# Will this change to a Trainium2 kernel pass its check?

The kernel runs 3 model parts in a row (vith, minicpm2, bitnet) on the 8 cores of one Trainium2 chip. It is written with Tile and Bass and kept as a source tree under src/, which a build step joins into one file. The check builds it, runs it in the instruction-level simulator with the race detector on, and compares the outputs with a reference. The source before the change passes.

## The change

~~~diff
--- a/src/minicpm2/attention.py
+++ b/src/minicpm2/attention.py
@@ -23,8 +23,8 @@
             mm = nc.tensor.matmul(ps[:, lo:], lhsT=sb["m_v"][0:rows, c, :], rhs=sb[f"m_pt{n}"][0:rows, j, c, lo:], start=c == 0, stop=c == last)
         done = k.pe.mark(mm)
         def take():
-            wait(nc.vector, k.pe, done)
-            return k.dve, k.dve.mark(nc.vector.tensor_copy(sb[f"m_mix{2 if j == 2 else '01'}{n}"][row : row + DIM, :], ps))
+            wait(nc.scalar, k.pe, done)
+            return k.act, k.act.mark(nc.scalar.copy(sb[f"m_mix{2 if j == 2 else '01'}{n}"][row : row + DIM, :], ps))
         return take
     return go
 def run(k, part, heads=range(HEADS)):
@@ -42,8 +42,8 @@
     banks, names = attention.used_banks(units), [f"m_pt{n}", "m_p", "m_stat"]
     k.finish(
         pe=[*banks, *names, *(["m_q01"] if set(heads) - {2} else []), *(["m_kq"] if set(heads) - {1} else []), *(["m_k2"] if set(heads) - {0} else []), "m_v", "ident", "causal"],
-        act=[*banks, *names],
-        dve=[*banks, *names, *[f"m_mix{m}{n}" for m in ("01", "2") if set(heads) & ({0, 1} if m == "01" else {2})]],
+        act=[*banks, *names, *[f"m_mix{m}{n}" for m in ("01", "2") if set(heads) & ({0, 1} if m == "01" else {2})]],
+        dve=[*banks, *names, *([f"m_mix2{n}"] if 2 in heads else [])],
     )
     yield
 
--- a/src/vith/attention.py
+++ b/src/vith/attention.py
@@ -13,9 +13,9 @@
             mm = pe.matmul(ps, lhsT=sb["v_v"][:, c, j * DIM : (j + 1) * DIM], rhs=sb[f"v_pt{n}"][:, j, c, :], start=c == 0, stop=c == 3)
         done = k.pe.mark(mm)
         def take():
-            wait(k.nc.vector, k.pe, done)
-            mixed[n] = k.dve.mark(k.nc.vector.tensor_copy(sb[f"v_mix{n}"][:, j, :], ps))
-            return k.dve, mixed[n]
+            wait(k.nc.scalar, k.pe, done)
+            mixed[n] = k.act.mark(k.nc.scalar.copy(sb[f"v_mix{n}"][:, j, :], ps))
+            return k.act, mixed[n]
         return take
     return go
 def run(k, mixed):
@@ -28,6 +28,6 @@
             mixes[len(units) - 1] = _mix(k, part, j, mixed)
     yield from attention.run(k, units, k.sb["v_p"], k.sb["v_stat"], mixes, by_act=lambda u: u % 2 == 0)
     used, names = attention.used_banks(units), ["v_pt0", "v_pt1", "v_p", "v_stat"]
-    k.finish(pe=[*used, *names, "v_q", "v_k", "v_v", "ident"], act=[*used, *names], dve=[*used, *names, "v_mix0", "v_mix1"])
+    k.finish(pe=[*used, *names, "v_q", "v_k", "v_v", "ident"], act=[*used, *names, "v_mix0", "v_mix1"], dve=[*used, *names])
     yield
 
--- a/src/vith/oproj.py
+++ b/src/vith/oproj.py
@@ -5,7 +5,7 @@
 def run(k, part, banks=PRODUCTS, mixed=None):
     sb, n = k.sb, part.name
     if mixed is not None:
-        wait(k.nc.tensor, k.dve, mixed[n])
+        wait(k.nc.tensor, k.act, mixed[n])
     yield from partial.project(
         k, part, sb[f"v_part{n}"][:], range(TILES),
         lambda s, m: sb["v_wo"][:, s, m * 128 : (m + 1) * 128], lambda s: sb[f"v_mix{n}"][:, s, :],
~~~

## Review

The change moves the copies that drain the mix matmuls from nc.vector to nc.scalar in src/minicpm2/attention.py and src/vith/attention.py, and retargets one wait in src/vith/oproj.py. What does the whole of the minicpm2 attention file hold, including the finish lists for act and dve?

~~~text
$ cat -n src/minicpm2/attention.py | sed -n '1,60p'
1	from src.common import attention
2	from src.common.section import wait
3	from src.minicpm2.config import DIM, HEADS, PART_TILES, TILE_SIZES, TILE_STARTS
4	def _operands(sb, j):
5	    if j == 0:
6	        return sb["m_q01"][0:64, :], sb["m_kq"][0:64, :]
7	    return (sb["m_q01"] if j == 1 else sb["m_kq"])[64:128, :], sb["m_k2"][64:128, :]
8	def _score(k, j, at, rows):
9	    sb, pe, end = k.sb, k.nc.tensor, at + rows
10	    q, key = _operands(sb, j)
11	    def go(ps):
12	        pe.matmul(ps, lhsT=q[:, at:end], rhs=key[:, 0:end], start=True, stop=False)
13	        return pe.matmul(ps[:, at:end], lhsT=sb["ident"][0:rows, 0:rows], rhs=sb["causal"][0:rows, 0:rows], start=False, stop=True)
14	    return go
15	def _mix(k, part, j):
16	    sb, nc, n = k.sb, k.nc, part.name
17	    row = 64 if j == 1 else 0
18	    def go(bank):
19	        ps = k.bank(bank, DIM, part.count, row0=row)
20	        last = PART_TILES[n][-1]
21	        for c in range(last + 1):
22	            rows, lo = TILE_SIZES[c], max(0, TILE_STARTS[c] - part.first)
23	            mm = nc.tensor.matmul(ps[:, lo:], lhsT=sb["m_v"][0:rows, c, :], rhs=sb[f"m_pt{n}"][0:rows, j, c, lo:], start=c == 0, stop=c == last)
24	        done = k.pe.mark(mm)
25	        def take():
26	            wait(nc.vector, k.pe, done)
27	            return k.dve, k.dve.mark(nc.vector.tensor_copy(sb[f"m_mix{2 if j == 2 else '01'}{n}"][row : row + DIM, :], ps))
28	        return take
29	    return go
30	def run(k, part, heads=range(HEADS)):
31	    sb, n = k.sb, part.name
32	    units, mixes = [], {}
33	    for j in heads:
34	        for i in PART_TILES[n]:
35	            at, rows = TILE_STARTS[i], TILE_SIZES[i]
36	            store = sb[f"m_pt{n}"][:, j, 0 : i + 1, at - part.first : at - part.first + rows]
37	            units.append(attention.Unit(rows, at + rows, _score(k, j, at, rows), TILE_STARTS[0 : i + 1], store))
38	        mixes[len(units) - 1] = _mix(k, part, j)
39	    if 2 in heads:
40	        k.dve.mark(k.nc.vector.memset(sb[f"m_mix2{n}"][64:128, :], 0.0))
41	    yield from attention.run(k, units, sb["m_p"], sb["m_stat"], mixes, by_act=lambda u: u % 2 == 0)
42	    banks, names = attention.used_banks(units), [f"m_pt{n}", "m_p", "m_stat"]
43	    k.finish(
44	        pe=[*banks, *names, *(["m_q01"] if set(heads) - {2} else []), *(["m_kq"] if set(heads) - {1} else []), *(["m_k2"] if set(heads) - {0} else []), "m_v", "ident", "causal"],
45	        act=[*banks, *names],
46	        dve=[*banks, *names, *[f"m_mix{m}{n}" for m in ("01", "2") if set(heads) & ({0, 1} if m == "01" else {2})]],
47	    )
48	    yield
~~~

The file shows the take closure at lines 25-27 on nc.vector, a memset of m_mix2 rows 64 to 128 on nc.vector at line 40, and finish lists at lines 43-47. Which lines in src/ name the mix tiles m_mix and v_mix, or the mixed dictionary, as readers, writers, placements or waits?

~~~text
$ grep -rnE '_mix|mixed' src
src/minicpm2/plan.py:52:        (f"m_mix01{_n}", (128, _p.count), BF16, _attn[0], _oproj),
src/minicpm2/plan.py:53:        (f"m_mix2{_n}", (128, _p.count), BF16, _attn[0], _oproj),
src/minicpm2/attention.py:15:def _mix(k, part, j):
src/minicpm2/attention.py:27:            return k.dve, k.dve.mark(nc.vector.tensor_copy(sb[f"m_mix{2 if j == 2 else '01'}{n}"][row : row + DIM, :], ps))
src/minicpm2/attention.py:38:        mixes[len(units) - 1] = _mix(k, part, j)
src/minicpm2/attention.py:40:        k.dve.mark(k.nc.vector.memset(sb[f"m_mix2{n}"][64:128, :], 0.0))
src/minicpm2/attention.py:46:        dve=[*banks, *names, *[f"m_mix{m}{n}" for m in ("01", "2") if set(heads) & ({0, 1} if m == "01" else {2})]],
src/minicpm2/oproj.py:6:    w, mix = (sb["m_wo01"], sb["m_wo2"]), (sb[f"m_mix01{n}"], sb[f"m_mix2{n}"])
src/minicpm2/oproj.py:10:        2, banks, ["m_wo01", "m_wo2", f"m_mix01{n}", f"m_mix2{n}"],
src/schedule.py:1:from src.bitnet import cache as b_cache, down as b_down, mix as b_mix, mlp as b_mlp, norms as b_norms, oproj as b_oproj, qkv as b_qkv, rope as b_rope, scores as b_scores, tables as b_tables
src/schedule.py:34:    mixed = {}
src/schedule.py:35:    weave(k, "v_attn", v_attention.run(k, mixed), (stream.beside(10), 0, 1), (warm(k, banks.SUM, 10, 1), 0, 1), (by(3, v_oproj.run(k, V0, mixed=mixed)), 7, 1))
src/schedule.py:97:    weave(k, "b_mix", b_mix.run(k))
src/schedule.py:98:    b_mix.share(k)
src/common/attention.py:54:    def take_mixes():
src/common/attention.py:65:        take_mixes()
src/common/attention.py:73:    take_mixes()
src/vith/plan.py:37:        (f"v_mix{_n}", (DIM, HEADS, _p.count), BF16, "v_attn", "v_attn"),
src/vith/attention.py:8:def _mix(k, part, j, mixed):
src/vith/attention.py:17:            mixed[n] = k.dve.mark(k.nc.vector.tensor_copy(sb[f"v_mix{n}"][:, j, :], ps))
src/vith/attention.py:18:            return k.dve, mixed[n]
src/vith/attention.py:21:def run(k, mixed):
src/vith/attention.py:28:            mixes[len(units) - 1] = _mix(k, part, j, mixed)
src/vith/attention.py:31:    k.finish(pe=[*used, *names, "v_q", "v_k", "v_v", "ident"], act=[*used, *names], dve=[*used, *names, "v_mix0", "v_mix1"])
src/vith/oproj.py:5:def run(k, part, banks=PRODUCTS, mixed=None):
src/vith/oproj.py:7:    if mixed is not None:
src/vith/oproj.py:8:        wait(k.nc.tensor, k.dve, mixed[n])
src/vith/oproj.py:11:        lambda s, m: sb["v_wo"][:, s, m * 128 : (m + 1) * 128], lambda s: sb[f"v_mix{n}"][:, s, :],
src/vith/oproj.py:12:        HEADS, banks, ["v_wo", f"v_mix{n}"],
src/bitnet/mix.py:20:    k.dve.mark(dve.tensor_tensor(by_pair(sb["b_mix"][:]), columns(out), new, op=ALU.add))
src/bitnet/mix.py:21:    k.finish(pe=[*B_MIX, "b_v", "b_pt", "b_pn", "ones"], dve=[*B_MIX, "b_mnew", "b_t", "b_mix"])
src/bitnet/mix.py:24:    exchange.gather(k, k.sb["b_hall"][:], k.sb["b_mix"][:].rearrange("p t n -> p (t n)"))
src/bitnet/plan.py:40:    ("b_mix", (128, HEADS, MINE), BF16, "b_attn", "b_oproj"),
~~~

The list gives the plan rows for m_mix and v_mix, the readers in the two oproj files, and take_mixes in src/common/attention.py. How does src/common/attention.py call the take closures, and which waits does it place on the returned counter?

~~~text
$ cat -n src/common/attention.py | sed -n '1,80p'
1	from src.common import banks
2	from src.common.hw import ALU, FN, X
3	from src.common.section import wait
4	RING = 3
5	def used_banks(units):
6	    return (*banks.SCORES[: len(units)], *banks.TURNS[: len(units)])
7	class Unit:
8	    def __init__(self, rows, keys, score, starts, store):
9	        self.rows, self.keys, self.score, self.starts, self.store = rows, keys, score, starts, store
10	def run(k, units, p_ring, stat, mixes, by_act):
11	    pe, dve, act = k.nc.tensor, k.nc.vector, k.nc.scalar
12	    n = len(units)
13	    scored, peaked, exped, normed, turned, stored = ({} for _ in range(6))
14	    free = {}
15	    ident = k.sb["ident"]
16	    def score(u):
17	        unit = units[u]
18	        if u - 3 in exped:
19	            wait(pe, k.act, exped[u - 3])
20	        scored[u] = k.pe.mark(unit.score(k.bank(banks.SCORES[u % 3], unit.rows, unit.keys)))
21	    def peak(u):
22	        unit, st = units[u], stat[0 : units[u].rows, u, :]
23	        ps = k.bank(banks.SCORES[u % 3], unit.rows, unit.keys)
24	        wait(dve, k.pe, scored[u])
25	        peaked[u] = k.dve.mark(dve.reduce_max(st[:, 0:1], ps, axis=X, negate=True))
26	        wait(act, k.dve, peaked[u])
27	        if u - RING in turned:
28	            wait(act, k.pe, turned[u - RING])
29	        p = p_ring[0 : unit.rows, u % RING, 0 : unit.keys]
30	        exped[u] = k.act.mark(act.activation(p, ps, FN.Exp, bias=st[:, 0:1], accum_out=st[:, 1:2]))
31	    def turn(u):
32	        unit, st = units[u], stat[0 : units[u].rows, u, :]
33	        p = p_ring[0 : unit.rows, u % RING, :]
34	        wait(dve, k.act, exped[u])
35	        wait(dve, k.dve, k.dve.mark(dve.reciprocal(st[:, 2:3], st[:, 1:2])))
36	        normed[u] = k.dve.mark(dve.tensor_scalar(p[:, 0 : unit.keys], p[:, 0 : unit.keys], st[:, 2:3], None, op0=ALU.mult))
37	        if u % 2 in free:
38	            wait(pe, *free[u % 2])
39	        wait(pe, k.dve, normed[u])
40	        ps = k.bank16(banks.TURNS[u % 2], 128, len(unit.starts) * unit.rows)
41	        for c, at in enumerate(unit.starts):
42	            tr = pe.transpose(ps[:, c * unit.rows : (c + 1) * unit.rows], p[:, at : at + 128], ident[0 : unit.rows, 0 : unit.rows])
43	        turned[u] = k.pe.mark(tr)
44	    def store(u):
45	        unit = units[u]
46	        src = k.bank16(banks.TURNS[u % 2], 128, len(unit.starts) * unit.rows).rearrange("p (c n) -> p c n", n=unit.rows)
47	        line, engine, copy = (k.act, act, act.copy) if by_act(u) else (k.dve, dve, dve.tensor_copy)
48	        wait(engine, k.pe, turned[u])
49	        stored[u] = free[u % 2] = (line, line.mark(copy(unit.store, src)))
50	    def mix(u):
51	        for v in range(max(0, u - 1), u + 1):
52	            wait(pe, *stored[v])
53	        pending.append((u % 2, mixes[u](banks.TURNS[u % 2])))
54	    def take_mixes():
55	        while pending:
56	            slot, take = pending.pop()
57	            free[slot] = take()
58	    pending = []
59	    score(0)
60	    for step in range(n + 2):
61	        if step + 1 < n:
62	            score(step + 1)
63	        if step < n:
64	            peak(step)
65	        take_mixes()
66	        yield
67	        if 0 <= step - 1 < n:
68	            turn(step - 1)
69	        if 0 <= step - 2 < n:
70	            store(step - 2)
71	            if step - 2 in mixes:
72	                mix(step - 2)
73	    take_mixes()
~~~

The run function takes each mix through take_mixes at lines 54-57, stores the returned pair in free and waits on it at line 38; exp at line 30 precedes take_mixes. It is not yet shown how counts work. How do Line, wait, Lines, section and weave in src/common/section.py count, rotate and order?

~~~text
$ cat -n src/common/section.py | sed -n '1,60p'
1	from contextlib import contextmanager
2	SETS = 3
3	class Line:
4	    def __init__(self, tc, name):
5	        self.sem, self.count = tc.alloc_semaphore(name), 0
6	    def mark(self, inst):
7	        inst.then_inc(self.sem, 1)
8	        self.count += 1
9	        return self.count
10	def wait(engine, line, count):
11	    if count:
12	        engine.wait_ge(line.sem, count)
13	class Lines:
14	    def __init__(self, tc):
15	        self.sets = [{n: Line(tc, f"{n}{i}") for n in ("pe", "act", "dve", "pool")} for i in range(SETS)]
16	        self.turn = 0
17	    def next(self):
18	        self.turn += 1
19	        lines = self.sets[self.turn % SETS]
20	        for line in lines.values():
21	            line.count = 0
22	        return lines
23	@contextmanager
24	def section(k, name):
25	    lines = k.lines.next()
26	    k.pe, k.act, k.dve, k.pool = (lines[n] for n in ("pe", "act", "dve", "pool"))
27	    k.done = {}
28	    with k.tc.tile_critical(name=name, done=k.done):
29	        yield
30	        for line in lines.values():
31	            if line.count:
32	                k.done.setdefault((line.sem, line.count), [])
33	def weave(k, name, main, *others):
34	    with section(k, name):
35	        for i, _ in enumerate(main):
36	            for stage, first, every in others:
37	                if i >= first and (i - first) % every == 0:
38	                    next(stage, None)
39	        for stage, _, _ in others:
40	            for _ in stage:
41	                pass
~~~

What does src/vith/attention.py hold in full, including unit order and the place of the last mark kept in mixed?

~~~text
$ cat -n src/vith/attention.py | sed -n '1,40p'
1	from src.common import attention
2	from src.common.hw import TOKENS
3	from src.common.parts import HALVES
4	from src.common.section import wait
5	from src.vith.config import DIM, HEADS
6	def _score(k, j, at):
7	    return lambda ps: k.nc.tensor.matmul(ps, lhsT=k.sb["v_q"][:, j, at : at + 128], rhs=k.sb["v_k"][:, j, :], start=True, stop=True)
8	def _mix(k, part, j, mixed):
9	    sb, pe, n = k.sb, k.nc.tensor, part.name
10	    def go(bank):
11	        ps = k.bank(bank, DIM, part.count)
12	        for c in range(4):
13	            mm = pe.matmul(ps, lhsT=sb["v_v"][:, c, j * DIM : (j + 1) * DIM], rhs=sb[f"v_pt{n}"][:, j, c, :], start=c == 0, stop=c == 3)
14	        done = k.pe.mark(mm)
15	        def take():
16	            wait(k.nc.vector, k.pe, done)
17	            mixed[n] = k.dve.mark(k.nc.vector.tensor_copy(sb[f"v_mix{n}"][:, j, :], ps))
18	            return k.dve, mixed[n]
19	        return take
20	    return go
21	def run(k, mixed):
22	    units, mixes = [], {}
23	    for part in HALVES:
24	        for j in range(HEADS):
25	            for i in range(2):
26	                store = k.sb[f"v_pt{part.name}"][:, j, :, i * 128 : (i + 1) * 128]
27	                units.append(attention.Unit(128, TOKENS, _score(k, j, part.first + i * 128), range(0, TOKENS, 128), store))
28	            mixes[len(units) - 1] = _mix(k, part, j, mixed)
29	    yield from attention.run(k, units, k.sb["v_p"], k.sb["v_stat"], mixes, by_act=lambda u: u % 2 == 0)
30	    used, names = attention.used_banks(units), ["v_pt0", "v_pt1", "v_p", "v_stat"]
31	    k.finish(pe=[*used, *names, "v_q", "v_k", "v_v", "ident"], act=[*used, *names], dve=[*used, *names, "v_mix0", "v_mix1"])
32	    yield
~~~

The mixed grep placed the weave of v_attn with v_oproj at src/schedule.py line 35. In what order does src/schedule.py run the minicpm2 attention, the output projections and the sections near them?

~~~text
$ cat -n src/schedule.py | sed -n '1,80p'
1	from src.bitnet import cache as b_cache, down as b_down, mix as b_mix, mlp as b_mlp, norms as b_norms, oproj as b_oproj, qkv as b_qkv, rope as b_rope, scores as b_scores, tables as b_tables
2	from src.common import banks, consts, vectors
3	from src.common.matmul import by, warm
4	from src.common.parts import A, B, C, V0, V1
5	from src.common.section import weave
6	from src.minicpm2 import attention as m_attention, mlp as m_mlp, norms as m_norms, oproj as m_oproj, output as m_output, qkv as m_qkv, tables as m_tables
7	from src.vith import attention as v_attention, embed, mlp as v_mlp, norms as v_norms, oproj as v_oproj, output as v_output, qkv as v_qkv
8	STAGES = ["start", "v_qkv", "v_attn", "v_mlp", "m_ab", "m_c", "b_attn", "b_oproj", "b_mlp", "tail", "end"]
9	def _start(k, stream):
10	    embed.load(k)
11	    embed.load_vectors(k)
12	    weave(k, "vectors_clear", vectors.clear(k))
13	    consts.build(k)
14	    stream.now(3)
15	    vectors.load(k)
16	    weave(k, "embed", embed.turn(k))
17	    for half in (V0, V1):
18	        weave(k, f"v_first{half.name}", v_norms.first(k, half))
19	        v_norms.share(k, half)
20	    m_tables.load(k, k.nc.sync)
21	    b_tables.load(k, k.nc.sync)
22	    m_tables.build(k)
23	    weave(k, "vectors", vectors.turn(k, 3))
24	    for half in (V0, V1):
25	        weave(k, f"v_bias{half.name}", v_norms.add_bias(k, half, "vith_b_o"))
26	    weave(k, "warm_start", warm(k, 3, 1, 8))
27	def _vith(k, stream):
28	    k.stage = "v_qkv"
29	    weave(k, "v_qkv0", v_qkv.run(k, V0), (stream.beside(6), 0, 1))
30	    weave(k, "v_qkv1", v_qkv.run(k, V1), (stream.beside(5), 0, 1))
31	    weave(k, "m_tables", m_tables.turn(k))
32	    weave(k, "b_tables", b_tables.build(k))
33	    k.stage = "v_attn"
34	    mixed = {}
35	    weave(k, "v_attn", v_attention.run(k, mixed), (stream.beside(10), 0, 1), (warm(k, banks.SUM, 10, 1), 0, 1), (by(3, v_oproj.run(k, V0, mixed=mixed)), 7, 1))
36	    v_oproj.share(k, V0)
37	    weave(k, "v_oproj1", v_oproj.run(k, V1, banks=banks.HIGH))
38	    v_oproj.share(k, V1)
39	    weave(k, "v_norm0", v_norms.second(k, V0))
40	    v_norms.share(k, V0)
41	    keys = [(lo, min(60, lo + 8), (5, 6, 3, 4)[i % 4], i % 2 == 0) for i, lo in enumerate(range(0, 60, 8))]
42	    weave(k, "v_norm1", b_cache.turns(k, keys), (v_norms.second(k, V1), 2, 1), (m_mlp.clear(k), 7, 1))
43	    v_norms.share(k, V1)
44	    k.stage = "v_mlp"
45	    weave(k, "v_up0", v_mlp.up(k, V0), (stream.beside(3), 0, 1))
46	    weave(k, "v_down0", v_mlp.down(k, V0))
47	    v_oproj.share(k, V0)
48	    weave(k, "v_up1", v_mlp.up(k, V1, banks=banks.HIGH[:2]))
49	    weave(k, "v_down1", v_mlp.down(k, V1, every=5), (_v0_to_m(k), 1, 1), (stream.beside(3), 0, 1))
50	    m_norms.share(k, A)
51	    m_norms.share(k, B)
52	    v_oproj.share(k, V1)
53	def _v0_to_m(k):
54	    yield from v_output.finish(k, V0)
55	    for part in (A, B):
56	        yield from m_norms.first(k, part, k.dve.count)
57	def _v1_to_m(k):
58	    yield from v_output.finish(k, V1)
59	    yield from m_norms.first(k, C, k.dve.count)
60	def _minicpm2(k, stream):
61	    k.stage = "m_ab"
62	    weave(k, "m_qkva", warm(k, 3, 1, 8), (m_qkv.run(k, A), 0, 1), (m_norms.keep_input(k, A), 0, 1))
63	    weave(k, "m_attna", m_attention.run(k, A), (m_qkv.run(k, B), 0, 1), (stream.beside(8, 2), 0, 1), (v_output.turn(k, V0, (2, 2)), 0, 1))
64	    v_output.store(k, V0)
65	    weave(k, "m_oproja", m_oproj.run(k, A))
66	    m_oproj.share(k, A)
67	    weave(k, "m_firstc", _v1_to_m(k), (m_norms.keep_input(k, B), 3, 1))
68	    m_norms.share(k, C)
69	    weave(k, "m_attnb01", m_attention.run(k, B, (0, 1)), (m_norms.second(k, A), 3, 1), (m_norms.keep_input(k, C), 1, 1), (warm(k, 0, 6, 2), 0, 1))
70	    m_norms.share(k, A)
71	    weave(k, "v_rows1", v_output.turn(k, V1, banks.TURNS))
72	    v_output.store(k, V1)
73	    weave(k, "m_gatea", m_mlp.gate_up(k, A, every=12, lag=1), (m_attention.run(k, B, (2,)), 0, 1), (stream.beside(6, 2), 0, 1))
74	    weave(k, "m_downa", m_mlp.down(k, A))
75	    m_oproj.share(k, A)
76	    weave(k, "m_oprojb", m_oproj.run(k, B, banks=banks.HIGH))
77	    m_oproj.share(k, B)
78	    weave(k, "m_qkvc", m_qkv.run(k, C), (stream.beside(5, 2), 0, 1))
79	    k.stage = "m_c"
80	    weave(k, "b_first", _a_to_bitnet(k), (warm(k, 0, 2, 2), 0, 1))
~~~

The schedule shows v_attn at line 35 woven with v_oproj, and m_attention in weaves at lines 63, 69 and 73. Open hazards are: v_mix0 read before its act copy; free pair on act; m_mix2 shared by dve and act; finish lists; waits in woven stages that leaned on dve order. Section lines 26-32 put lines into k.done with an empty list, and k.finish is called by the stages; the definition has not been seen. Where in src/ are finish, bank, bank16 and done defined or used, apart from calls?

~~~text
$ grep -rnE 'def (finish|bank|bank16|named|warm|by|pipeline|stage)\b|\.done\b|\.count\b' src
src/minicpm2/output.py:10:def finish(k, part, half=None):
src/minicpm2/mlp.py:10:    each = min(hi - lo, 512 // part.count // 2 * 2)
src/minicpm2/mlp.py:13:        (128, part.count, [[(sb[w][:, t, at : at + 128], h[:, :, t, :]) for t in range(TILES)] for at in HID_STARTS[m : m + each]])
src/minicpm2/mlp.py:16:    size, gated, multiplied = each * part.count, {}, {}
src/minicpm2/plan.py:51:        (f"m_pt{_n}", (128, HEADS, max(PART_TILES[_n]) + 1, _p.count), BF16, *_attn),
src/minicpm2/plan.py:52:        (f"m_mix01{_n}", (128, _p.count), BF16, _attn[0], _oproj),
src/minicpm2/plan.py:53:        (f"m_mix2{_n}", (128, _p.count), BF16, _attn[0], _oproj),
src/minicpm2/plan.py:56:        (f"m_hid{_n}", (128, HID_TILES, _p.count), BF16, *_mlp),
src/minicpm2/attention.py:19:        ps = k.bank(bank, DIM, part.count, row0=row)
src/minicpm2/qkv.py:7:    ps = k.bank(bank, rows, part.count)
src/minicpm2/qkv.py:12:    nc, sb, n = k.nc, k.sb, part.count
src/minicpm2/qkv.py:19:    nc, sb, n = k.nc, k.sb, part.count
src/minicpm2/qkv.py:55:    ps = k.bank(1, 128, part.count)
src/schedule.py:56:        yield from m_norms.first(k, part, k.dve.count)
src/schedule.py:59:    yield from m_norms.first(k, C, k.dve.count)
src/schedule.py:85:    yield from b_norms.first(k, k.dve.count)
src/common/parts.py:6:        self.first, self.count = first, CORES * width
src/common/parts.py:7:        self.end = first + self.count
src/common/norm.py:72:    wait(nc.vector, k.dve, k.dve.count)
src/common/partial.py:6:    each = min(4, 512 // part.count)
src/common/partial.py:8:    groups = [(128, part.count, [[(lhs(s, m), rhs(s)) for s in range(steps)] for m in cut]) for cut in cuts]
src/common/section.py:5:        self.sem, self.count = tc.alloc_semaphore(name), 0
src/common/section.py:8:        self.count += 1
src/common/section.py:9:        return self.count
src/common/section.py:21:            line.count = 0
src/common/section.py:27:    k.done = {}
src/common/section.py:28:    with k.tc.tile_critical(name=name, done=k.done):
src/common/section.py:31:            if line.count:
src/common/section.py:32:                k.done.setdefault((line.sem, line.count), [])
src/common/stream.py:24:        if self.counts.get("section") is not k.done:
src/common/stream.py:25:            self.counts = {"section": k.done}
src/common/stream.py:33:        k.done.setdefault((sem, before + 16), []).append(k.sb[load.name][:])
src/common/stream.py:42:        while not line.count:
src/common/stream.py:45:            k.nc.sync.wait_ge(line.sem, line.count)
src/common/matmul.py:2:def pipeline(k, groups, banks, take, every=None, lag=0):
src/common/matmul.py:25:def by(steps, stage):
src/common/matmul.py:29:def warm(k, bank, steps, count):
src/common/kernel.py:9:    def bank(self, i, rows, cols, row0=0, col0=0):
src/common/kernel.py:11:    def bank16(self, i, rows, cols, row0=0, col0=0):
src/common/kernel.py:14:    def finish(self, **used):
(50 lines in all)
~~~

src/common/kernel.py line 14 holds finish, and lines 9 and 11 hold bank and bank16. What does finish record per engine, at which count, and how are bank and tile names attached?

~~~text
$ cat -n src/common/kernel.py | sed -n '1,40p'
1	from src.common.hw import BF16
2	from src.common.section import Lines
3	class Kernel:
4	    def __init__(self, tc, ins, outs, arena):
5	        self.tc, self.nc, self.ins, self.outs = tc, tc.nc, ins, outs
6	        self.sb, self.banks = arena, arena.banks
7	        self.lines = Lines(tc)
8	        self.dram = {}
9	    def bank(self, i, rows, cols, row0=0, col0=0):
10	        return self.banks[i][row0 : row0 + rows, col0 : col0 + cols]
11	    def bank16(self, i, rows, cols, row0=0, col0=0):
12	        view = self.banks[i][row0 : row0 + rows, :].bitcast(BF16)
13	        return view[:, col0 : col0 + cols]
14	    def finish(self, **used):
15	        for name, things in used.items():
16	            line = getattr(self, name)
17	            assert line.count, name
18	            listed = self.done.setdefault((line.sem, line.count), [])
19	            listed.extend((self.banks[t] if isinstance(t, int) else self.sb[t])[:] for t in things)
20	    def named(self, *aps):
21	        return [self.sb.name_of[ap.tensor.name] for ap in aps]
~~~

m_qkv.run for part B is woven with attention on part A at src/schedule.py line 63, so its writes to m_q01, m_kq, m_k2 and m_v may have leaned on dve order. Which engines write which ranges in src/minicpm2/qkv.py, behind which waits?

~~~text
$ cat -n src/minicpm2/qkv.py | sed -n '1,80p'
1	from src.common.hw import ALU
2	from src.common.section import wait
3	from src.minicpm2.config import DIM, PART_TILES, TILES, TILE_SIZES, TILE_STARTS
4	OUT = ("m_q01", "m_kq")
5	def _product(k, part, bank, rows, lo):
6	    h = k.sb[f"m_hall{part.name}"][:].rearrange("p r (t n) -> p r t n", n=part.width)
7	    ps = k.bank(bank, rows, part.count)
8	    for t in range(TILES):
9	        mm = k.nc.tensor.matmul(ps, lhsT=k.sb["m_wqkv"][:, t, lo : lo + rows], rhs=h[:, :, t, :], start=t == 0, stop=t == TILES - 1)
10	    return ps, k.pe.mark(mm)
11	def _first_term(k, part, i, ps, v):
12	    nc, sb, n = k.nc, k.sb, part.count
13	    wait(nc.scalar, k.pe, v)
14	    raw = k.act.mark(nc.scalar.copy(sb["m_raw"][:, i, 0:n], ps))
15	    wait(nc.vector, k.act, raw)
16	    t1 = k.dve.mark(nc.vector.scalar_tensor_tensor(sb["m_t1"][:, i, 0:n], ps, sb["m_scale"][:, i : i + 1], sb["m_cos"][:, part.cols], op0=ALU.mult, op1=ALU.mult))
17	    return raw, t1
18	def _cross_term(k, part, i, bank, raw):
19	    nc, sb, n = k.nc, k.sb, part.count
20	    ps = k.bank(bank, 128, n)
21	    wait(nc.tensor, k.act, raw)
22	    v = k.pe.mark(nc.tensor.matmul(ps, lhsT=sb["m_turn"][:], rhs=sb["m_raw"][:, i, 0:n], start=True, stop=True))
23	    wait(nc.vector, k.pe, v)
24	    v = k.dve.mark(nc.vector.scalar_tensor_tensor(sb["m_t2"][:, i, 0:n], ps, sb["m_scale"][:, i : i + 1], sb["m_sin"][:, part.cols], op0=ALU.mult, op1=ALU.mult))
25	    wait(nc.vector, k.dve, v)
26	    return k.dve.mark(nc.vector.tensor_tensor(sb[OUT[i]][:, part.cols], sb["m_t1"][:, i, 0:n], sb["m_t2"][:, i, 0:n], op=ALU.add))
27	def _turn_values(k, part, bank, copied):
28	    nc, sb = k.nc, k.sb
29	    tiles = PART_TILES[part.name]
30	    rows = TILE_SIZES[tiles[0]]
31	    ps = k.bank16(bank, rows, len(tiles) * DIM)
32	    wait(nc.tensor, k.act, copied)
33	    for i, c in enumerate(tiles):
34	        tr = nc.tensor.transpose(ps[:, i * DIM : (i + 1) * DIM], sb["m_vt"][:, TILE_STARTS[c] : TILE_STARTS[c] + rows], sb["ident"][0:DIM, 0:DIM])
35	    wait(nc.vector, k.pe, k.pe.mark(tr))
36	    k.dve.mark(nc.vector.tensor_copy(sb["m_v"][0:rows, tiles[0] : tiles[-1] + 1, :], ps.rearrange("p (c d) -> p c d", d=DIM)))
37	def run(k, part):
38	    nc, sb = k.nc, k.sb
39	    ps1, v = _product(k, part, 0, 128, 128)
40	    raw1, cos1 = _first_term(k, part, 1, ps1, v)
41	    yield
42	    ps0, v = _product(k, part, 1, 128, 0)
43	    raw0, cos0 = _first_term(k, part, 0, ps0, v)
44	    yield
45	    wait(nc.tensor, k.dve, cos1)
46	    turned1 = _cross_term(k, part, 1, 0, raw1)
47	    wait(nc.tensor, k.dve, cos0)
48	    psv, v = _product(k, part, 1, DIM, 256)
49	    wait(nc.scalar, k.pe, v)
50	    copied = k.act.mark(nc.scalar.copy(sb["m_vt"][:, part.cols], psv))
51	    yield
52	    wait(nc.tensor, k.dve, turned1)
53	    turned0 = _cross_term(k, part, 0, 0, raw0)
54	    wait(nc.tensor, k.act, copied)
55	    ps = k.bank(1, 128, part.count)
56	    v = k.pe.mark(nc.tensor.matmul(ps, lhsT=sb["swap"][0:64, :], rhs=sb["m_kq"][0:64, part.cols], start=True, stop=True))
57	    wait(nc.scalar, k.pe, v)
58	    k.act.mark(nc.scalar.copy(sb["m_k2"][64:128, part.cols], ps[64:128, :]))
59	    yield
60	    wait(nc.tensor, k.dve, turned0)
61	    _turn_values(k, part, 0, copied)
62	    k.finish(
63	        pe=[0, 1, f"m_hall{part.name}", "m_wqkv", "m_turn", "m_raw", "m_kq", "m_vt", "swap", "ident"],
64	        act=[0, 1, "m_raw", "m_vt", "m_k2"],
65	        dve=[0, 1, "m_t1", "m_t2", "m_q01", "m_kq", "m_v", "m_cos", "m_sin", "m_scale"],
66	    )
67	    yield
~~~

finish at kernel.py lines 14-19 lists tiles at the current count of a line, and qkv writes m_q01, m_kq, m_k2 and m_vt in the columns of its part, m_v in the tiles of its part, and m_raw, m_t1 and m_t2 in columns 0:n. DIM, HEADS, PART_TILES, TILE_STARTS and TILE_SIZES set the rows of the copies and the units per section. What values do the config files in src/ give them?

~~~text
$ grep -rnE '^(DIM|HEADS|PART_TILES|TILE_STARTS|TILE_SIZES|SCORES|TURNS|PRODUCTS|HIGH|WIDE|SUM|B_[A-Z]+|HALVES|A|B|C|V0|V1|TILES|TOKENS|[A-Z_0-9, ]+) *=' src
src/main.py:10:RECEIVERS = ("v_hall", "v_rs", "m_hall", "m_rs", "b_hall", "b_mine", "b_xs", "b_hidall", "b_outall", "m_rowsall")
src/minicpm2/config.py:1:NAME = "minicpm2"
src/minicpm2/config.py:2:WIDTH = 1536
src/minicpm2/config.py:3:TILES = WIDTH // 128
src/minicpm2/config.py:4:TILE_OF = [*range(10), 0, 1]
src/minicpm2/config.py:5:HEADS = 3
src/minicpm2/config.py:6:DIM = 64
src/minicpm2/config.py:7:HIDDEN = 480
src/minicpm2/config.py:8:HID_STARTS = (0, 128, 256, 352)
src/minicpm2/config.py:9:HID_TILES = 4
src/minicpm2/config.py:10:SCALE = 0.125
src/minicpm2/config.py:11:DAMP = 0.194
src/minicpm2/config.py:12:TILE_SIZES = (96, 80, 80, 128, 128)
src/minicpm2/config.py:13:TILE_STARTS = (0, 96, 176, 256, 384)
src/minicpm2/config.py:14:PART_TILES = {"a": (0,), "b": (1, 2), "c": (3, 4)}
src/minicpm2/plan.py:5:SHARDS = {
src/minicpm2/plan.py:9:PARTS = (HEADS + 2) * DIM
src/minicpm2/plan.py:10:ENTRIES = [
src/minicpm2/plan.py:39:_LIVES = {
src/minicpm2/plan.py:63:LOADS = [
src/minicpm2/qkv.py:4:OUT = ("m_q01", "m_kq")
src/schedule.py:8:STAGES = ["start", "v_qkv", "v_attn", "v_mlp", "m_ab", "m_c", "b_attn", "b_oproj", "b_mlp", "tail", "end"]
src/common/parts.py:10:V0 = Part("0", 0, 32, 0)
src/common/parts.py:11:V1 = Part("1", 32, 32, 256)
src/common/parts.py:12:HALVES = (V0, V1)
src/common/parts.py:13:A = Part("a", 0, 12, 0)
src/common/parts.py:14:B = Part("b", 12, 20, 96)
src/common/parts.py:15:C = Part("c", 32, 32, 256)
src/common/parts.py:16:THIRDS = (A, B, C)
src/common/norm.py:4:WIDE = 12 * 32
src/common/norm.py:5:_LIVES = (("v0", "start", "v_mlp"), ("v1", "start", "v_mlp"), ("ma", "v_mlp", "m_ab"), ("mb", "v_mlp", "b_attn"), ("mc", "m_ab", "b_mlp"), ("b", "m_c", "end"))
src/common/norm.py:6:ENTRIES = [
src/common/section.py:2:SETS = 3
src/common/arena.py:3:ALIGN = 64
src/common/arena.py:4:SPARE = 1024
src/common/banks.py:1:PRODUCTS = (0, 1)
src/common/banks.py:2:WIDE = (0, 1, 3, 4)
src/common/banks.py:3:HIGH = (3, 4, 5, 6)
src/common/banks.py:4:SUM = 2
src/common/banks.py:5:LN_STAT = 7
(114 lines in all)
~~~

The number of V0 units decides whether mixed already holds the count of V0's last copy when v_oproj starts at step 7 of src/schedule.py line 35. What values do HEADS, DIM and TILES have in the vith config?

~~~text
$ grep -rnE = src/vith/config.py
1:NAME = "vith"
2:WIDTH = 1280
3:TILES = WIDTH // 128
4:HEADS = 2
5:DIM = 80
6:MINE = HEADS * DIM
7:HIDDEN = 640
8:HID_TILES = HIDDEN // 128
9:SCALE = 0.111803399
10:EPS = 1e-06
~~~

vith has 2 heads, so V0 ends at unit 3. The readers of m_mix01 and m_mix2 stand in src/minicpm2/oproj.py. Does that file wait on a counter of its own or leave the order to the section entry and the done lists?

~~~text
$ cat -n src/minicpm2/oproj.py | sed -n '1,30p'
1	from src.common import exchange, partial
2	from src.common.banks import PRODUCTS
3	from src.minicpm2.config import TILES
4	def run(k, part, banks=PRODUCTS):
5	    sb, n = k.sb, part.name
6	    w, mix = (sb["m_wo01"], sb["m_wo2"]), (sb[f"m_mix01{n}"], sb[f"m_mix2{n}"])
7	    yield from partial.project(
8	        k, part, sb[f"m_part{n}"][:], range(TILES),
9	        lambda s, m: w[s][:, m * 128 : (m + 1) * 128], lambda s: mix[s][:],
10	        2, banks, ["m_wo01", "m_wo2", f"m_mix01{n}", f"m_mix2{n}"],
11	    )
12	def share(k, part):
13	    exchange.swap(k, k.sb[f"m_rs{part.name}"][:], k.sb[f"m_part{part.name}"][:])
~~~

src/minicpm2/oproj.py has no wait of its own; the order is left to the done lists. The hazards are weighed on the lines that were read. Does the changed kernel pass its check?

## Verdict

1. The change moves the PSUM drain of each mix from nc.vector to nc.scalar, its mark from k.dve to k.act, and the v_oproj wait to k.act.
2. Bank reuse: take returns (k.act, count) into free (common/attention.py 57). turn waits on that pair (38) before TURNS is rewritten. The copy still waits for the mix matmul. Closed.
3. v_mix0 read early, the weightiest risk: vith has 2 heads, so V0 ends at unit 3; its mix is issued in step 5 and taken in step 6. v_oproj starts at step 7 (schedule.py 35), and vith/oproj.py 8 now waits on k.act, matching mixed. Closed.
4. m_mix2: the dve memset covers rows 64-128, the act copy rows 0-64 (DIM 64). Both lists keep m_mix2. Closed.
5. Later sections: finish runs after the final take_mixes (line 73), so the act count covers every copy; oproj gets its order through done. Closed.
6. Lost dve waits: qkv B writes other columns and m_v tiles 1-2, while A reads columns 0-95 and tile 0. Closed.
7. Deadlock: waits name marks already issued in program order; act meets the mix after its exp. Closed.

Forecast: passes.

## The check

~~~text
tile_stack_vith_minicpm2_bitnet.py: 50 modules, 1744 lines
Relative error of output 0 in the simulator: 3.357e-03
Relative error of output 1 in the simulator: 3.805e-03
Relative error of output 2 in the simulator: 6.495e-03
1 passed
~~~

## What the pass rests on

The changed kernel passed. On the lines read, the v_oproj wait repeats an earlier PE wait: turn(5) in common/attention.py line 38 already waits for the take of unit 3, before step 7. The wait of nc.scalar inside take has no such double in the lines read. Does the race detector catch the act copy without it?

The wait of nc.scalar on k.pe in take of src/vith/attention.py guards the PSUM read of the moved copy: the copy must follow the last mix matmul of its bank. The nearest other act waits are in peak: for unit 6 they reach scored[6] through dve and turned[3], both issued on PE before the mix of unit 3. Nothing read orders that mix before the copy, so the kernel should fail with a data race on a TURNS bank, reported by the race detector as RaceCondition.

~~~diff
--- a/src/vith/attention.py
+++ b/src/vith/attention.py
@@ -13,7 +13,6 @@
             mm = pe.matmul(ps, lhsT=sb["v_v"][:, c, j * DIM : (j + 1) * DIM], rhs=sb[f"v_pt{n}"][:, j, c, :], start=c == 0, stop=c == 3)
         done = k.pe.mark(mm)
         def take():
-            wait(k.nc.scalar, k.pe, done)
             mixed[n] = k.act.mark(k.nc.scalar.copy(sb[f"v_mix{n}"][:, j, :], ps))
             return k.act, mixed[n]
         return take
~~~

The build likely succeeds and the simulator stops in the v_attn section with a RaceCondition between a PE mix matmul and the act copy on bank 6 or 7, likely bank 7.

~~~text
tile_stack_vith_minicpm2_bitnet.py: 50 modules, 1743 lines
E   concourse.bass_interp.WorkerRaceCondition: Worker process crashed during simulation: 1 (exit code 1), 2 (exit code 1), 3 (exit code 1), 4 (exit code 1), 5 (exit code 1), 6 (exit code 1), 7 (exit code 1), 8 (exit code 1)
E   Worker 1 raised bass_rust.PsumBankConflict: PSUM bank conflict (core 0): Activation READ(bank7) and the earlier PE WRITE(bank7) both use PSUM bank 7, partitions 0-31, and nothing orders them: the earlier instruction is PE instruction #230 and engine Activation is only synchronized with PE instructions through #221. Two engines may not access one 2048-byte PSUM bank within the same 32-partition quadrant at the same time, reads included and whether or not their bytes overlap (here partitions 0-79 on PE and 0-79 on Activation): the bank is one single-ported RAM per partition and the hardware does not arbitrate. On trn2 the NEFF runs to completion and NRT reports TRAINIUM_NC_ERROR_TYPE_PSUM_COLLISION (NRT_EXEC_COMPLETED_WITH_ERR, code 1004), a colliding read can return corrupted data and a colliding Activation or DVE write is mostly dropped; measured for every pairing of a PE write, an Activation read or write and a DVE read or write in one block, clean across quadrants and across banks. Order the two with a semaphore wait, or put them on different banks. (neuron-cc's scheduler fence
E   Prior Instruction I-812 :  PE Matmult out=[dt.float32@bank7_set:[[512, 80], [1, 256]]] in=[dt.bfloat16@timed_kernel/v_pt0_142_set+768:[[2048, 128], [1, 256]], dt.bfloat16@timed_kernel/v_v_135_set+480:[[640, 128], [1, 80]]] start_tensor_calc=False stop_tensor_calc=True tile_size=(128, 128) tile_position=(0, 0)  update:S[pe1]++1 layer=timed_kernel
E   Current Instruction I-820 : ACT TensorCopy out=[dt.bfloat16@timed_kernel/v_mix0_143_set:[[512, 80], [1, 256]]] in=[dt.float32@bank7_set:[[512, 80], [1, 256]]]  update:S[act1]++1 layer=timed_kernel
E   Prior WRITE AP: PhysicalAccessPattern(ap=[[512, 80], [1, 256]], offset=0, dtype=dt.float32, dynamic_ap_info=None, memref='bank7', memsetref='bank7_set', shape_register=None, bass_ap=None)
E   Current READ AP: PhysicalAccessPattern(ap=[[512, 80], [1, 256]], offset=0, dtype=dt.float32, dynamic_ap_info=None, memref='bank7', memsetref='bank7_set', shape_register=None, bass_ap=None)
E   Prior Instruction Traceback:
E     File "test_sim_stack_vith_minicpm2_bitnet.py", line 1161, in test_tile_stack_vith_minicpm2_bitnet
E       _rtest()
E     File "test_sim_stack_vith_minicpm2_bitnet.py", line 867, in test_tile_stack_vith_minicpm2_bitnet
E       _ret = tile_stack_vith_minicpm2_bitnet_kernel(tc, ins, outs)
E     File "src/main.py:20, in tile_stack_vith_minicpm2_bitnet_kernel
E       schedule__run(k, common_stream__Stream(k, vith_plan__LOADS + bitnet_plan__KEYS + minicpm2_plan__LOADS + bitnet_plan__LOADS, schedule__STAGES))
E     File "src/schedule.py:135, in schedule__run
E       schedule___vith(k, stream)
E     File "src/schedule.py:35, in schedule___vith
E       common_section__weave(k, "v_attn", vith_attention__run(k, mixed), (stream.beside(10), 0, 1), (common_matmul__warm(k, common_banks__SUM, 10, 1), 0, 1), (common_matmul__by(3, vith_oproj__run(k, common_parts__V0, mixed=mixed)), 7, 1))
E     File "src/common/section.py:35, in common_section__weave
E       for i, _ in enumerate(main):
E     File "src/vith/attention.py:28, in vith_attention__run
E       yield from common_attention__run(k, units, k.sb["v_p"], k.sb["v_stat"], mixes, by_act=lambda u: u % 2 == 0)
E     File "src/common/attention.py:72, in common_attention__run
E       mix(step - 2)
E     File "src/common/attention.py:53, in mix
E       pending.append((u % 2, mixes[u](common_banks__TURNS[u % 2])))
E     File "src/vith/attention.py:13, in go
E       mm = pe.matmul(ps, lhsT=sb["v_v"][:, c, j * vith_config__DIM : (j + 1) * vith_config__DIM], rhs=sb[f"v_pt{n}"][:, j, c, :], start=c == 0, stop=c == 3)
E   Current Instruction Traceback:
E     File "test_sim_stack_vith_minicpm2_bitnet.py", line 1161, in test_tile_stack_vith_minicpm2_bitnet
E       _rtest()
E     File "test_sim_stack_vith_minicpm2_bitnet.py", line 867, in test_tile_stack_vith_minicpm2_bitnet
E       _ret = tile_stack_vith_minicpm2_bitnet_kernel(tc, ins, outs)
E     File "src/main.py:20, in tile_stack_vith_minicpm2_bitnet_kernel
E       schedule__run(k, common_stream__Stream(k, vith_plan__LOADS + bitnet_plan__KEYS + minicpm2_plan__LOADS + bitnet_plan__LOADS, schedule__STAGES))
E     File "src/schedule.py:135, in schedule__run
E       schedule___vith(k, stream)
E     File "src/schedule.py:35, in schedule___vith
E       common_section__weave(k, "v_attn", vith_attention__run(k, mixed), (stream.beside(10), 0, 1), (common_matmul__warm(k, common_banks__SUM, 10, 1), 0, 1), (common_matmul__by(3, vith_oproj__run(k, common_parts__V0, mixed=mixed)), 7, 1))
E     File "src/common/section.py:35, in common_section__weave
E       for i, _ in enumerate(main):
...
E       free[slot] = take()
E     File "src/vith/attention.py:16, in take
E       mixed[n] = k.act.mark(k.nc.scalar.copy(sb[f"v_mix{n}"][:, j, :], ps))
E   (The other workers' errors are in this exception's `raised`, and on stderr.)
1 failed
~~~

## Why

The change moves each vith and minicpm2 mix copy to nc.scalar together with its wait on k.pe. The pairs that take returns and the v_oproj wait now name k.act, and the mix tiles enter the act lists, with m_mix2 also left on the dve list for its memset. That kernel passed. With only the wait in take of src/vith/attention.py removed, worker 1 raised PsumBankConflict on bank 7: nothing ordered the copy into v_mix0 after PE instruction #230, a mix matmul, since Activation was synchronized with PE only through #221. The runs do not isolate the v_oproj wait, the finish lists or the minicpm2 wait. To carry away: the v_mix copy held with a k.pe wait on its own engine, vector before and scalar after, and the scalar copy failed without it.

Read before the verdict: src/minicpm2/attention.py:1-60, src/common/attention.py:1-80, src/common/section.py:1-60, src/vith/attention.py:1-40, src/schedule.py:1-80, src/common/kernel.py:1-40, src/minicpm2/qkv.py:1-80, src/minicpm2/oproj.py:1-30.
